# Will this change to a Trainium2 kernel pass its check?

The kernel runs 3 model parts in a row (tinystar, lstm, stablelm) on the 8 cores of one Trainium2 chip. It is written with Tile and Bass and kept as a source tree under src/, which a build step joins into one file. The check builds it, runs it in the instruction-level simulator with the race detector on, and compares the outputs with a reference. The source before the change passes.

## The change

~~~diff
--- a/src/common/order.py
+++ b/src/common/order.py
@@ -51,8 +51,9 @@
     def arrived(self, lane, tensor):
         for dma, n in self.arrivals.get(tensor.name, ()):
             lane.wait(dma, n)
-    def load(self, lane, out, in_, *tensors, engine=None):
-        n = lane.mark((engine or self.lanes.nc.sync).dma_start(out=out, in_=in_), 16)
+    def load(self, lane, out, in_, *tensors, engine=None, run=None):
+        cap = {"max_dma_last_dim": run} if run else {}
+        n = lane.mark((engine or self.lanes.nc.sync).dma_start(out=out, in_=in_, **cap), 16)
         if tensors:
             self.done(lane, *tensors)
         return n
--- a/src/common/stream.py
+++ b/src/common/stream.py
@@ -1,7 +1,7 @@
 RING = 10
 class Load:
-    def __init__(self, tensor, *copies):
-        self.tensor, self.copies, self.names = tensor, copies, [tensor.name]
+    def __init__(self, tensor, *copies, run=None):
+        self.tensor, self.copies, self.names, self.run = tensor, copies, [tensor.name], run
     def over(self, *tensors):
         self.names += [t.name for t in tensors]
         return self
@@ -36,7 +36,7 @@
             s.sp.wait(lane, lane.n)
             s.claim(s.sp, *load.names)
             for out, in_ in load.copies:
-                s.load(lane, out, in_)
+                s.load(lane, out, in_, run=load.run)
             s.hand(lane, load.tensor)
             s.arrivals.setdefault(load.tensor.name, []).append((lane, lane.n))
             self.sent += 1
--- a/src/duet.py
+++ b/src/duet.py
@@ -40,14 +40,14 @@
     def pieces(self):
         low, high = (0, 1), (2, 3)
         return (
-            (self.pump(1), self.second_drive, self.own_inputs(0), self.by_step(2), self.by_step(3), self.drive(1, low), self.turn(1)),
-            (self.pump(1), self.own_inputs(1), self.drive(1, high), self.turn(3)),
-            (self.pump(1), self.project(0), self.first_rows, self.by_step(4), self.by_step(5), self.drive(2, low), self.turn(2)),
-            (self.pump(1), self.own_inputs(2), self.drive(2, high), self.statistics, self.by_step(6), self.by_step(7), self.turn(3)),
-            (self.pump(1), self.own_inputs(3), self.turned, self.drive(3, low), self.turn(2)),
-            (self.pump(1), self.drive(3, high), self.qkv(0)),
-            (self.pump(1), self.qkv(1), self.project(1), self.turn(1)),
-            (self.pump(1), self.qkv(2), self.project(2)),
+            (self.pump(2), self.second_drive, self.own_inputs(0), self.by_step(2), self.by_step(3), self.drive(1, low), self.turn(1)),
+            (self.pump(2), self.own_inputs(1), self.drive(1, high), self.turn(1)),
+            (self.pump(2), self.project(0), self.first_rows, self.by_step(4), self.by_step(5), self.drive(2, low), self.turn(1)),
+            (self.pump(2), self.own_inputs(2), self.drive(2, high), self.statistics, self.by_step(6), self.by_step(7), self.turn(1)),
+            (self.pump(2), self.own_inputs(3), self.turned, self.drive(3, low), self.turn(1)),
+            (self.pump(2), self.drive(3, high), self.qkv(0)),
+            (self.pump(2), self.qkv(1), self.project(1)),
+            (self.pump(2), self.qkv(2), self.project(2)),
         )
     def sends(self):
         ls, sl, gather = self.ls, self.sl, self.exchange.gather
--- a/src/schedule.py
+++ b/src/schedule.py
@@ -25,7 +25,7 @@
     w_back, w_in, h0a, h0b, c0, *rest = lstm_load.loads(ins, c, ls)
     start = [c0.over(slots[6]), *rest, w_v.over(slots[6]), h0a.over(slots[0]), w_q.over(slots[0]), h0b.over(slots[1]), w_k.over(slots[1])]
     wkv, w_q1, w_o1 = second[:3]
-    return [*first, *keys[0], *keys[1], wkv, w_q1, w_o1, *second[3:9], w_back, w_in, *keys[2], *keys[3], *second[9:], *keys[4], *start,
+    return [*first, wkv, *keys[0], w_q1, w_o1, *second[3:9], w_back, w_in, *keys[1], *keys[2], *keys[3], *second[9:], *keys[4], *start,
             *(half for pair in keys[5:] for half in pair), *values, w_o]
 def run(tc, ins, outs):
     nc = tc.nc
--- a/src/stablelm/load.py
+++ b/src/stablelm/load.py
@@ -32,7 +32,7 @@
 def cache(tensors, src, parts=1):
     n = CHUNK // parts
     view = lambda b: src[b:b + n].rearrange("b h (hi lo) e -> (h hi) b (lo e)", lo=4)
-    return [Load(t, (t[:, k * n:(k + 1) * n, :], view(CHUNK * i + k * n))) for i, t in enumerate(tensors) for k in range(parts)]
+    return [Load(t, (t[:, k * n:(k + 1) * n, :], view(CHUNK * i + k * n)), run=512) for i, t in enumerate(tensors) for k in range(parts)]
 def weights(ins, p):
     view = lambda name: ins["stablelm_w_" + name].rearrange("(k p) n -> p k n", p=P)
     return [Load(t, (t[:], view(name))) for t, name in zip((*p.w, p.w_o), "qkvo")]
--- a/src/tinystar/attend.py
+++ b/src/tinystar/attend.py
@@ -1,7 +1,7 @@
 from src.common.order import Section
 from src.common.types import P, Act, Alu, Axis
 from src.tinystar.config import E, GROUPS, JT, PER, ROWS, upper
-PASS = (0, 2, 1, 3)
+PASS = (3, 1, 2, 0)
 class Attend:
     def __init__(self, s, arena, c, p, l):
         self.s, self.nc, self.arena, self.c, self.p, self.l = s, s.lanes.nc, arena, c, p, l
@@ -155,7 +155,7 @@
                     a.invert(g - 1)
                 if j == 3 and g:
                     a.divide(g - 1)
-                if j % 2 and g + 1 < GROUPS:
+                if j % 2 == 0 and g + 1 < GROUPS:
                     a.score(4 * (g + 1) + j // 2)
                     a.top(4 * (g + 1) + j // 2)
             if g + 1 < GROUPS:
--- a/src/tinystar/layers.py
+++ b/src/tinystar/layers.py
@@ -7,12 +7,12 @@
         exchange.gather(p.kvall[l][:], p.kv[:])
         if l == 0:
             start.later(lanes, arena, c, p, ins, gap, vectors)
-        attend.run(lanes, arena, c, p, l, stream, (7, 12)[l])
+        attend.run(lanes, arena, c, p, l, stream, (7, 14)[l])
         if l == 0:
             start.second_vectors(lanes, arena, c, p)
             lanes.nc.gpsimd.memset(p.qt[E:E + 1, :, :], 0.0)
             between()
         else:
             before_last()
-        ffn.run(lanes, arena, c, p, l, keys, stream, ((1, 8), (1, 12))[l])
+        ffn.run(lanes, arena, c, p, l, keys, stream, ((1, 6), (1, 12))[l])
 
--- a/src/tinystar/project.py
+++ b/src/tinystar/project.py
@@ -59,6 +59,8 @@
         keys_values(s, arena, p, l, tiles)
         s.done(s.pe, p.xn, c.ident)
         queries(s, arena, p, l, p.slots.take(), tiles)
+        if l:
+            cached.turn(s, 1)
         s.done(s.dve, p.ht, p.rstd)
         s.done(s.act, p.ht)
 
~~~

## Review

The diff adds cached.turn(s, 1) inside src/tinystar/project.py for the second layer and removes several turns from src/duet.py. This look starts at the hunk of project.py: what does cached refer to there, and what do queries, keys_values and the slots do around the new line?

~~~text
$ cat -n src/tinystar/project.py | sed -n '1,70p'
1	from src.common import norm
2	from src.common.order import Section
3	from src.common.types import P, Act, Alu
4	from src.tinystar.config import B_A, B_KV, B_Q, D, E, G_A, HALF, HEADS, KT, PER, ROWS, SCALE
5	def normed(s, arena, c, p, l, gain, bias):
6	    vec = p.vec[l]
7	    ready = norm.centre(s, p.xn[:, 0:HALF], p.x[0][:], p)
8	    ready = norm.centre(s, p.xn[:, HALF:D], p.x[1][:], p)
9	    tiles = []
10	    for h, lane in enumerate((s.dve, s.act)):
11	        ps = arena.bank16(6 + h)
12	        n = norm.turn(s, c, 6 + h, ps, [p.xn[:, k::KT] for k in range(3 * h, 3 * h + 3)], ready)
13	        lane.wait(s.pe, n)
14	        for i in range(3):
15	            k = 3 * h + i
16	            out = norm.scale(s, lane, p.ht[:, k, :], ps[:, i * P:(i + 1) * P], vec[:, gain + k:gain + k + 1], vec[:, bias + k:bias + k + 1])
17	            tiles.append((lane, out))
18	    return tiles
19	def chain(s, out, weights, p, tiles):
20	    for k in range(KT):
21	        s.pe.wait(*tiles[k])
22	        last = s.lanes.nc.tensor.matmul(out, lhsT=weights(k), rhs=p.ht[:, k, :], start=k == 0, stop=k == KT - 1)
23	    return s.pe.mark(last)
24	def keys_values(s, arena, p, l, tiles):
25	    out = arena.bank(0)[:, 0:P]
26	    n = chain(s, out, lambda k: p.wkv[l][:, k, :], p, tiles)
27	    s.dve.wait(s.pe, n)
28	    s.dve.mark(s.lanes.nc.vector.tensor_scalar(p.kv[:], out, p.vec[l][:, B_KV:B_KV + 1], None, Alu.add))
29	    s.hand(s.dve, p.kv)
30	    s.done(s.dve, arena.pairs[0])
31	    s.done(s.pe, p.wkv[l], arena.pairs[0])
32	def queries(s, arena, p, l, w, tiles):
33	    nc = s.lanes.nc
34	    for n in range(HEADS // 2):
35	        out = arena.bank(2 + n)[:, 0:P]
36	        s.claim(s.pe, 2 + n)
37	        ready = chain(s, out, lambda k: w[:, k, n * P:(n + 1) * P], p, tiles)
38	        for half, lane in enumerate((s.act, s.dve)):
39	            h, rows = 2 * n + half, slice(half * E, (half + 1) * E)
40	            dst = p.qt[0:E, h // PER, :].rearrange("p (m h i) -> p m h i", h=PER, i=ROWS)[:, :, h % PER, :]
41	            src, bias = out[rows].rearrange("p (m i) -> p m i", i=ROWS), p.vec[l][rows, B_Q + h:B_Q + h + 1]
42	            lane.wait(s.pe, ready)
43	            if half:
44	                lane.mark(nc.vector.tensor_scalar(dst, src, SCALE, bias, Alu.mult, Alu.add))
45	            else:
46	                lane.mark(nc.scalar.activation(dst, src, Act.Identity, bias=bias, scale=SCALE))
47	            s.done(lane, arena.pairs[1 + n // 2])
48	    p.slots.free(s, w)
49	    s.done(s.pe, p.ht, *arena.pairs[1:])
50	    s.done(s.dve, p.qt, p.vec[l])
51	    s.done(s.act, p.qt, p.vec[l])
52	def run(lanes, arena, c, p, l, cached):
53	    norm.power(lanes, c, p)
54	    with Section(lanes, f"project{l}") as s:
55	        if l:
56	            cached.turn(s, 3, (s.act,))
57	        tiles = normed(s, arena, c, p, l, G_A, B_A)
58	        s.done(s.dve, p.mv, p.xn, *p.x)
59	        keys_values(s, arena, p, l, tiles)
60	        s.done(s.pe, p.xn, c.ident)
61	        queries(s, arena, p, l, p.slots.take(), tiles)
62	        s.done(s.dve, p.ht, p.rstd)
63	        s.done(s.act, p.ht)
~~~

In project.run, cached is a parameter that already has turn(s, 3, (s.act,)) at line 56 before normed; queries writes arena.bank(2 + n) and claims those numbers on s.pe. From that name, this grep asks where turn and cached are defined or used in src/.

~~~text
$ grep -rnE 'def turn|\.turn\(|cached|def pump|PASS\b|after_turn|class Keys' src
src/duet.py:10:    def turn(self, n):
src/duet.py:11:        return lambda s: self.keys.turn(s, n)
src/duet.py:12:    def pump(self, n):
src/duet.py:33:    def turned(self, s):
src/duet.py:43:            (self.pump(1), self.second_drive, self.own_inputs(0), self.by_step(2), self.by_step(3), self.drive(1, low), self.turn(1)),
src/duet.py:44:            (self.pump(1), self.own_inputs(1), self.drive(1, high), self.turn(3)),
src/duet.py:45:            (self.pump(1), self.project(0), self.first_rows, self.by_step(4), self.by_step(5), self.drive(2, low), self.turn(2)),
src/duet.py:46:            (self.pump(1), self.own_inputs(2), self.drive(2, high), self.statistics, self.by_step(6), self.by_step(7), self.turn(3)),
src/duet.py:47:            (self.pump(1), self.own_inputs(3), self.turned, self.drive(3, low), self.turn(2)),
src/duet.py:49:            (self.pump(1), self.qkv(1), self.project(1), self.turn(1)),
src/duet.py:65:            self.keys.turn(s, 5)
src/duet.py:72:            self.keys.turn(s, 32 - self.keys.next)
src/tinystar/project.py:12:        n = norm.turn(s, c, 6 + h, ps, [p.xn[:, k::KT] for k in range(3 * h, 3 * h + 3)], ready)
src/tinystar/project.py:52:def run(lanes, arena, c, p, l, cached):
src/tinystar/project.py:56:            cached.turn(s, 3, (s.act,))
src/tinystar/ffn.py:44:def run(lanes, arena, c, p, l, cached, stream, loads):
src/tinystar/ffn.py:57:            cached.turn(s, 3, (s.act,))
src/tinystar/attend.py:4:PASS = (0, 2, 1, 3)
src/tinystar/attend.py:10:        self.order = [(g, m) for g in range(GROUPS) for m in PASS]
src/tinystar/attend.py:64:    def turn(self, g, j):
src/tinystar/attend.py:150:                a.turn(g, j)
src/common/norm.py:17:def turn(s, c, bank, ps, tiles, ready):
src/common/stream.py:33:    def pump(self, s, n=1):
src/lstm/start.py:5:def turned(lanes, arena, c, p, x, exchange):
src/stablelm/heads.py:10:def turned(s, arena, c, p):
src/stablelm/heads.py:15:        n = norm.turn(s, c, 6 + h, ps, [p.xn[:, k * P:(k + 1) * P] for k in range(4 * h, 4 * h + 4)], ready[h])
src/stablelm/keys.py:4:class Keys:
src/stablelm/keys.py:8:    def turn(self, s, n, lanes=None):
~~~

The grep placed the definition of turn in class Keys at src/stablelm/keys.py:8, and src/duet.py:72 turns 32 minus self.keys.next. Following that, this look asks which keys each turn reads, when it waits for their arrival, which banks it writes and which tiles it releases.

~~~text
$ cat -n src/stablelm/keys.py | sed -n '1,50p'
1	from src.common.types import P
2	from src.stablelm.config import CHUNK
3	BLOCK = 4
4	class Keys:
5	    def __init__(self, lanes, arena, c, p):
6	        self.nc, self.arena, self.c, self.p = lanes.nc, arena, c, p
7	        self.next, self.section, self.copied = 0, None, {}
8	    def turn(self, s, n, lanes=None):
9	        if self.section is not s:
10	            self.section, self.copied = s, {}
11	        nc, lanes = self.nc, lanes or (s.dve, s.act)
12	        for q in range(self.next, self.next + n):
13	            at, ps = q * BLOCK % CHUNK, self.arena.bank16(4 + q % 2)
14	            tensor = self.p.keys[q * BLOCK // CHUNK]
15	            block = tensor[:, at:at + BLOCK, :].rearrange("p b n -> p (b n)")
16	            lane = lanes[q % len(lanes)]
17	            s.arrived(s.pe, tensor)
18	            s.claim(s.pe, 4 + q % 2)
19	            if q - 2 in self.copied:
20	                s.pe.wait(*self.copied[q - 2])
21	            for i in range(8):
22	                last = nc.tensor.transpose(ps[:, i * P:(i + 1) * P], block[:, i * P:(i + 1) * P], self.c.ident[:])
23	            k = s.pe.mark(last)
24	            lane.wait(s.pe, k)
25	            self.copied[q] = (lane, lane.mark((nc.scalar.copy if lane is s.act else nc.vector.tensor_copy)(block, ps)))
26	            s.give(4 + q % 2, *self.copied[q])
27	            s.done(s.pe, tensor, self.c.ident, self.arena.pairs[2])
28	            s.done(lane, tensor, self.arena.pairs[2])
29	        self.next += n
~~~

The grep also pointed to pump at src/common/stream.py:33, whose arguments in src/duet.py the diff doubles. This look asks how pump claims a slot, what it does with lane.n before each load, and what happens when the list runs short.

~~~text
$ cat -n src/common/stream.py | sed -n '1,60p'
1	RING = 10
2	class Load:
3	    def __init__(self, tensor, *copies):
4	        self.tensor, self.copies, self.names = tensor, copies, [tensor.name]
5	    def over(self, *tensors):
6	        self.names += [t.name for t in tensors]
7	        return self
8	class Slots:
9	    def __init__(self, tensors):
10	        self.tensors, self.put, self.got = tensors, 0, 0
11	    def free(self, s, *tensors):
12	        s.hand(s.pe, *tensors)
13	        for t in tensors:
14	            s.give(t.name, s.pe)
15	    def load(self, view):
16	        self.put += 1
17	        t = self.tensors[(self.put - 1) % len(self.tensors)]
18	        return Load(t, (t[:], view))
19	    def halves(self, low, high):
20	        load = self.load(low)
21	        half = load.tensor.shape[0] // 2
22	        return Load(load.tensor, (load.tensor[0:half], low), (load.tensor[half:], high))
23	    def take(self):
24	        self.got += 1
25	        return self.tensors[(self.got - 1) % len(self.tensors)]
26	class Stream:
27	    def __init__(self, lanes):
28	        self.lanes = lanes
29	        self.rings = [lanes.dma(f"ring{i}") for i in range(RING)]
30	        self.loads, self.sent = [], 0
31	    def add(self, loads):
32	        self.loads += loads
33	    def pump(self, s, n=1):
34	        for load in self.loads[self.sent:self.sent + n]:
35	            lane = self.rings[self.sent % RING]
36	            s.sp.wait(lane, lane.n)
37	            s.claim(s.sp, *load.names)
38	            for out, in_ in load.copies:
39	                s.load(lane, out, in_)
40	            s.hand(lane, load.tensor)
41	            s.arrivals.setdefault(load.tensor.name, []).append((lane, lane.n))
42	            self.sent += 1
~~~

Keys.turn waits at lines 17-20 for arrivals, claims bank 4 + q % 2, and adds a copy wait only for q - 2 inside the same Section; pump waits for the earlier uses of its ring inside the same Section, claims every name of the load and sends. This look asks what claim, give, hand, done and arrived each wait for in src/common/order.py.

~~~text
$ cat -n src/common/order.py | sed -n '1,80p'
1	class Lane:
2	    def __init__(self, engine, sem):
3	        self.engine, self.sem, self.n, self.seen = engine, sem, 0, {}
4	    def mark(self, inst, by=1):
5	        inst.then_inc(self.sem, by)
6	        self.n += by
7	        return self.n
8	    def wait(self, other, n):
9	        if n > self.seen.get(other, 0):
10	            self.engine.wait_ge(other.sem, n)
11	            self.seen[other] = n
12	    def wait_self(self):
13	        self.wait(self, self.n)
14	class Lanes:
15	    def __init__(self, tc):
16	        nc = tc.nc
17	        self.tc, self.nc = tc, nc
18	        self.pe = Lane(nc.tensor, tc.alloc_semaphore("lane_pe"))
19	        self.act = Lane(nc.scalar, tc.alloc_semaphore("lane_act"))
20	        self.dve = Lane(nc.vector, tc.alloc_semaphore("lane_dve"))
21	        self.pool = Lane(nc.gpsimd, tc.alloc_semaphore("lane_pool"))
22	        self.sp = Lane(nc.sync, None)
23	        self.dmas = []
24	    def dma(self, name):
25	        lane = Lane(None, self.tc.alloc_semaphore(name))
26	        self.dmas.append(lane)
27	        return lane
28	class Section:
29	    def __init__(self, lanes, name):
30	        self.lanes, self.name, self.keys, self.credits, self.arrivals = lanes, name, {}, {}, {}
31	        self.ends, self.hands = {}, []
32	        self.pe, self.act, self.dve, self.pool, self.sp = lanes.pe, lanes.act, lanes.dve, lanes.pool, lanes.sp
33	    def _all(self):
34	        return [self.pe, self.act, self.dve, self.pool, self.sp, *self.lanes.dmas]
35	    def __enter__(self):
36	        for lane in self._all():
37	            lane.n, lane.seen = 0, {}
38	        self.guard = self.lanes.tc.tile_critical(name=self.name, done=self.keys)
39	        self.guard.__enter__()
40	        return self
41	    def done(self, lane, *tensors):
42	        self.ends.setdefault(lane, {}).update((t.name, t) for t in tensors)
43	    def hand(self, lane, *tensors, skip=0):
44	        self.hands.append((lane, lane.n + skip, tensors))
45	    def give(self, what, lane, n=None):
46	        self.credits.setdefault(what, []).append((lane, lane.n if n is None else n))
47	    def claim(self, lane, *what):
48	        for one in what:
49	            for other, n in self.credits.pop(one, ()):
50	                lane.wait(other, n)
51	    def arrived(self, lane, tensor):
52	        for dma, n in self.arrivals.get(tensor.name, ()):
53	            lane.wait(dma, n)
54	    def load(self, lane, out, in_, *tensors, engine=None):
55	        n = lane.mark((engine or self.lanes.nc.sync).dma_start(out=out, in_=in_), 16)
56	        if tensors:
57	            self.done(lane, *tensors)
58	        return n
59	    def __exit__(self, *args):
60	        if args[0] is None:
61	            for lane, n, tensors in self.hands:
62	                self.keys.setdefault((lane.sem, min(n, lane.n)), []).extend(t[:] for t in tensors)
63	            for lane in self._all():
64	                if lane.n:
65	                    self.keys.setdefault((lane.sem, lane.n), []).extend(t[:] for t in self.ends.get(lane, {}).values())
66	        return self.guard.__exit__(*args)
~~~

The pump and the turn counts of the diff's hunk in src/duet.py are consumed in src/duet.py, where line 65 of the grep turns 5 blocks and line 72 those left of 32. This look asks which pieces, turns and pumps each step holds, and which section turns the blocks left of the 32 at the end.

~~~text
$ cat -n src/duet.py | sed -n '1,80p'
1	from src.common import norm
2	from src.common.order import Section
3	from src.lstm import cell, project, start, steps
4	from src.stablelm import attend, heads, load, output
5	class Duet:
6	    def __init__(self, lanes, arena, c, ls, sl, keys, stream, exchange):
7	        self.lanes, self.arena, self.c, self.ls, self.sl, self.stream, self.exchange = lanes, arena, c, ls, sl, stream, exchange
8	        self.keys = keys
9	        self.own = [lanes.dma(f"own{i}") for i in range(5)]
10	    def turn(self, n):
11	        return lambda s: self.keys.turn(s, n)
12	    def pump(self, n):
13	        return lambda s: self.stream.pump(s, n)
14	    def drive(self, i, quarters, step=(0, 1)):
15	        return lambda s: cell.drive(s, self.arena, self.c, self.ls, i, quarters, step)
16	    def second_drive(self, s):
17	        s.pe.wait(s.dve, 2)
18	        self.drive(0, range(4), (1,))(s)
19	    def by_step(self, n):
20	        return lambda s: s.give(("inputs", n // 2), s.dve, cell.by_step(s, s.dve, self.ls, n // 2, n % 2))
21	    def own_inputs(self, i):
22	        def piece(s):
23	            s.sp.wait(s.dve, s.dve.n)
24	            project.own_columns(s, self.c, self.ls, i, self.own[i])
25	        return piece
26	    def project(self, i):
27	        return lambda s: project.pair(s, self.arena, self.c, self.ls, i, 7)
28	    def first_rows(self, s):
29	        project.first_rows(s, self.arena, self.c, self.ls, 6)
30	    def statistics(self, s):
31	        heads.statistics(s, self.sl)
32	        load.own_input(s, self.c, self.sl, self.own[4])
33	    def turned(self, s):
34	        heads.turned(s, self.arena, self.c, self.sl)
35	    def qkv(self, part):
36	        return lambda s: heads.project(s, self.arena, self.c, self.sl, part)
37	    def spread(self, s):
38	        n = heads.rotate(s, self.sl)
39	        heads.spread(s, self.arena, self.c, self.sl, n)
40	    def pieces(self):
41	        low, high = (0, 1), (2, 3)
42	        return (
43	            (self.pump(1), self.second_drive, self.own_inputs(0), self.by_step(2), self.by_step(3), self.drive(1, low), self.turn(1)),
44	            (self.pump(1), self.own_inputs(1), self.drive(1, high), self.turn(3)),
45	            (self.pump(1), self.project(0), self.first_rows, self.by_step(4), self.by_step(5), self.drive(2, low), self.turn(2)),
46	            (self.pump(1), self.own_inputs(2), self.drive(2, high), self.statistics, self.by_step(6), self.by_step(7), self.turn(3)),
47	            (self.pump(1), self.own_inputs(3), self.turned, self.drive(3, low), self.turn(2)),
48	            (self.pump(1), self.drive(3, high), self.qkv(0)),
49	            (self.pump(1), self.qkv(1), self.project(1), self.turn(1)),
50	            (self.pump(1), self.qkv(2), self.project(2)),
51	        )
52	    def sends(self):
53	        ls, sl, gather = self.ls, self.sl, self.exchange.gather
54	        inputs = lambda n: lambda: start.send_inputs(ls, self.exchange, n)
55	        tokens = lambda n: lambda: self.outputs.tokens(self.exchange, ls, n)
56	        rows = lambda i: lambda: self.outputs.rows(self.exchange, ls, i)
57	        return ((inputs(4), inputs(5)), (inputs(6), inputs(7)), (lambda: gather(sl.x[:], ls.first[:]),), (tokens(0), tokens(1)),
58	                (tokens(2), tokens(3), rows(0)), (tokens(4), tokens(5)), (tokens(6), tokens(7), rows(1)), (rows(2),))
59	    def run(self, x, outputs):
60	        self.outputs = outputs
61	        lanes, arena, c, ls, sl = self.lanes, self.arena, self.c, self.ls, self.sl
62	        start.turned(lanes, arena, c, ls, x, self.exchange)
63	        start.start_state(lanes, arena, c, ls)
64	        with Section(lanes, "wait") as s:
65	            self.keys.turn(s, 5)
66	        for n, (pieces, sends) in enumerate(zip(self.pieces(), self.sends())):
67	            steps.run(lanes, arena, c, ls, n, self.exchange, pieces, sends)
68	            if n == 3:
69	                norm.power(lanes, c, sl)
70	        with Section(lanes, "last_rows") as s:
71	            self.stream.pump(s, len(self.stream.loads) - self.stream.sent)
72	            self.keys.turn(s, 32 - self.keys.next)
73	            self.spread(s)
74	            self.project(3)(s)
75	        outputs.rows(self.exchange, ls, 3)
76	        outputs.store(0)
77	        with Section(lanes, "decode") as s:
78	            d = attend.Decode(s, arena, c, sl)
79	            d.prepare()
80	            for g in range(4):
~~~

The diff moves wkv and keys[1] within the list that src/schedule.py returns, and pump sends strictly in that order. This look asks what the full list is, which tensors its loads lie over, and how the layers are called.

~~~text
$ cat -n src/schedule.py | sed -n '1,80p'
1	from src.common.arena import Arena
2	from src.common.consts import Consts
3	from src.common.exchange import Exchange
4	from src.common.order import Lanes, Section
5	from src.common.stream import Stream
6	from src.duet import Duet
7	from src.outputs import PARTS, Outputs
8	from src.lstm import load as lstm_load
9	from src.lstm.config import STEPS
10	from src.lstm.plan import Plan as LstmPlan
11	from src.stablelm import load as stablelm_load
12	from src.stablelm.keys import Keys
13	from src.stablelm.plan import Plan as StablelmPlan
14	from src.tinystar import layers as tinystar
15	from src.tinystar import load as tinystar_load
16	from src.tinystar.plan import Plan as TinystarPlan
17	SENDS = 2 + STEPS + STEPS + 1 + PARTS + STEPS // 2 + 2 + 1
18	def all_loads(ins, c, ts, ls, sl):
19	    first, second = tinystar_load.loads(ins, ts, 0), tinystar_load.loads(ins, ts, 1)
20	    halves = stablelm_load.cache(sl.keys, ins["stablelm_k_past"], 2)
21	    keys = [halves[i:i + 2] for i in range(0, len(halves), 2)]
22	    values = stablelm_load.cache(sl.values, ins["stablelm_v_past"], 2)
23	    w_q, w_k, w_v, w_o = stablelm_load.weights(ins, sl)
24	    slots = ts.slots.tensors
25	    w_back, w_in, h0a, h0b, c0, *rest = lstm_load.loads(ins, c, ls)
26	    start = [c0.over(slots[6]), *rest, w_v.over(slots[6]), h0a.over(slots[0]), w_q.over(slots[0]), h0b.over(slots[1]), w_k.over(slots[1])]
27	    wkv, w_q1, w_o1 = second[:3]
28	    return [*first, *keys[0], *keys[1], wkv, w_q1, w_o1, *second[3:9], w_back, w_in, *keys[2], *keys[3], *second[9:], *keys[4], *start,
29	            *(half for pair in keys[5:] for half in pair), *values, w_o]
30	def run(tc, ins, outs):
31	    nc = tc.nc
32	    arena, lanes = Arena(nc), Lanes(tc)
33	    ts, ls, sl = TinystarPlan(arena), LstmPlan(arena), StablelmPlan(arena)
34	    outputs = Outputs(nc, outs)
35	    c = Consts(lanes, arena)
36	    stream = Stream(lanes)
37	    stream.add(all_loads(ins, c, ts, ls, sl))
38	    keys = Keys(lanes, arena, c, sl)
39	    buffers = [*(t[:] for t in (*ts.kvall, *ls.xt, *ls.state, sl.x, *sl.mixall, sl.y2all)), *outputs.buffers()]
40	    vectors = lanes.dma("sl_vectors")
41	    with Exchange(tc, SENDS, buffers) as exchange:
42	        def between():
43	            with Section(lanes, "sl_small") as s:
44	                stablelm_load.small(s, ins, sl, vectors)
45	        def before_last():
46	            with Section(lanes, "sl_columns") as s:
47	                stablelm_load.columns(s, arena, c, sl, 4)
48	        tinystar.run(lanes, arena, c, ts, stream, exchange, ins, between, before_last, keys)
49	        Duet(lanes, arena, c, ls, sl, keys, stream, exchange).run(ts.x, outputs)
50	    nc.sync.dma_start(out=outs[2][:, :], in_=sl.y2all[:].rearrange("b r n -> b (r n)"))
~~~

src/common/order.py shows claim waiting on nothing when its number has no credit, and queries gives none. Hazards: (A) the new turn over bank 4 or 5 still being read; (B) loads sent after their readers; (C) attend's changed PASS and parity; (D) the run cap; (E) bytes over slots. From project.py's import, what are HEADS and the other values in src/tinystar/config.py?

~~~text
$ grep -rnE . src/tinystar/config.py
1:LAYERS = 2
2:TOKENS, D, HEADS, E, FFN = 1024, 768, 12, 64, 3072
3:KT = D // 128
4:EPS = 1e-5
5:SCALE = 0.125
6:NEG = -1e30
7:JT = 8
8:HALF = D // 2
9:GROUPS, PER = 3, 4
10:ROWS = 32
11:G_A, B_A, G_M, B_M, B_UP, B_Q, B_KV = 0, 6, 12, 18, 24, 48, 60
12:VECTORS = 61
13:def upper(h):
14:    return h // 6, h % 6
~~~

This look follows hazard C: src/tinystar/attend.py holds PASS and the parity of the diff. How do its score, top and turn order banks, and does the new order of passes break a bank?

~~~text
$ cat -n src/tinystar/attend.py | sed -n '1,80p'
1	from src.common.order import Section
2	from src.common.types import P, Act, Alu, Axis
3	from src.tinystar.config import E, GROUPS, JT, PER, ROWS, upper
4	PASS = (0, 2, 1, 3)
5	class Attend:
6	    def __init__(self, s, arena, c, p, l):
7	        self.s, self.nc, self.arena, self.c, self.p, self.l = s, s.lanes.nc, arena, c, p, l
8	        self.scored, self.topped, self.based, self.turned, self.weighed, self.mixed = ({} for _ in range(6))
9	        self.rowed, self.inverted, self.ended = {}, {}, {}
10	        self.order = [(g, m) for g in range(GROUPS) for m in PASS]
11	        self.chunks = []
12	    def keys(self):
13	        s, nc, p, kvall = self.s, self.nc, self.p, self.p.kvall[self.l]
14	        by_tile = lambda rows: kvall[rows].rearrange("p r (j i) -> p j r i", i=16)
15	        out = lambda t, rows, j: t[rows, j:j + 4, :].rearrange("p j (r i) -> p j r i", i=16)
16	        low, high = slice(0, E), slice(E, P)
17	        for t, rows in ((p.kt, low), (p.vrow, high)):
18	            for j in (0, 4):
19	                n = s.act.mark(nc.scalar.copy(out(t, rows, j), by_tile(rows)[:, j:j + 4]))
20	            if t is p.kt:
21	                self.keyed = n
22	        s.done(s.act, p.kt, p.vrow, kvall)
23	        s.pe.wait(s.act, n)
24	        ps = self.arena.bank16(7)
25	        for j in range(JT):
26	            last = nc.tensor.transpose(ps[:, j * E:(j + 1) * E], p.vrow[high, j, :], self.c.ident[high, high])
27	        n = s.pe.mark(last)
28	        s.act.wait(s.pe, n)
29	        self.valued = s.act.mark(nc.scalar.copy(p.vt[:], ps[:, 0:JT * E].rearrange("p (j e) -> p j e", e=E)))
30	    def score(self, n):
31	        s, nc, p, (g, m) = self.s, self.nc, self.p, self.order[n]
32	        if n >= 2:
33	            s.pe.wait(s.dve, self.topped[n - 2])
34	        lhs = p.qt[:, g, m * P:(m + 1) * P]
35	        keys = p.kvall[self.l][:].rearrange("p r (j i) -> p j r i", i=16)
36	        nj = 2 * m + 2
37	        for b in range(0, nj, 4):
38	            tiles, last = min(4, nj - b), b + 4 >= nj
39	            out = self.arena.bank(b // 4 if m > 1 else 2)
40	            nc.tensor.matmul(out[:, 0:tiles * P], lhsT=lhs, rhs=keys[:, b:b + tiles], start=True, stop=not last)
41	        self.scored[n] = s.pe.mark(nc.tensor.matmul(out[:, (tiles - 2) * P:tiles * P], lhsT=self.c.ident[:], rhs=p.mask[:], start=False, stop=True))
42	    def top(self, n):
43	        s, (g, m) = self.s, self.order[n]
44	        s.dve.wait(s.pe, self.scored[n])
45	        ps = self.arena.bank(0, 2) if m > 1 else self.arena.bank(2)
46	        col = self.p.top[:, 4 * g + m:4 * g + m + 1]
47	        self.topped[n] = s.dve.mark(self.nc.vector.reduce_max(col, ps[:, 0:(2 * m + 2) * P], axis=Axis.X, negate=True))
48	    def chunk(self):
49	        n = len(self.chunks)
50	        if n >= 2:
51	            self.s.pe.wait(*self.chunks[n - 2])
52	        return self.arena.bank(4 + n % 2)
53	    def base(self, g):
54	        s, nc, p = self.s, self.nc, self.p
55	        ps = self.chunk()[E:E + 1, :]
56	        s.pe.wait(s.dve, self.topped[4 * g + 3])
57	        for m in range(4):
58	            last = nc.tensor.matmul(ps[:, m * P:(m + 1) * P], lhsT=p.top[:, 4 * g + m:4 * g + m + 1], rhs=self.c.ident[:], start=m == 0,
59	                                    stop=m == 3, skip_group_check=True)
60	        n = s.pe.mark(last)
61	        s.dve.wait(s.pe, n)
62	        self.based[g] = s.dve.mark(nc.vector.tensor_copy(p.qt[E:E + 1, g, :], ps))
63	        self.chunks.append((s.dve, self.based[g]))
64	    def turn(self, g, j):
65	        s, nc, p = self.s, self.nc, self.p
66	        first = j // 2 * P
67	        ps = self.chunk()[:, 0:512 - first]
68	        s.pe.wait(s.act, self.keyed)
69	        s.pe.wait(s.dve, self.based[g])
70	        nc.tensor.matmul(ps, lhsT=p.kt[:, j, :], rhs=p.qt[:, g, first:], start=True, stop=False)
71	        mask = p.maskt[:, j % 2].rearrange("p m n -> p (m n)")[:, 0:512 - first]
72	        self.turned[g, j] = s.pe.mark(nc.tensor.matmul(ps, lhsT=self.c.ident[:], rhs=mask, start=False, stop=True))
73	        self.chunks.append(None)
74	    def weigh(self, g, j):
75	        s, p, n = self.s, self.p, 8 * g + j
76	        bank = 4 + (len(self.chunks) - 1) % 2
77	        s.act.wait(s.pe, self.turned[g, j])
78	        if n >= 4:
79	            s.act.wait(s.pe, self.mixed[divmod(n - 4, 8)])
80	        cols = 512 - j // 2 * P
~~~

The second half of src/tinystar/attend.py holds the loop of the diff's second hunk in that file. Which score, top and turn happens at which j, and where does the pump of 12 or 14 loads stand?

~~~text
$ cat -n src/tinystar/attend.py | sed -n '81,160p'
81	        self.weighed[g, j] = s.act.mark(self.nc.scalar.activation(p.pt[n % 4][:, 0:cols], self.arena.bank(bank)[:, 0:cols], Act.Exp))
82	        self.chunks[-1] = (s.act, self.weighed[g, j])
83	    def mix(self, g, j):
84	        s, nc, p, n = self.s, self.nc, self.p, 8 * g + j
85	        s.pe.wait(s.act, self.weighed[g, j])
86	        if j == 0:
87	            s.pe.wait(s.act, self.valued)
88	            if g >= 2:
89	                s.pe.wait(s.dve, self.ended[g - 2])
90	            if g:
91	                s.pe.wait(s.dve, self.inverted[g - 1])
92	        first, weights = j // 2, p.pt[n % 4]
93	        out = self.arena.bank(6 + g % 2)[0:E, first * P:]
94	        nc.tensor.matmul(out, lhsT=p.vt[:, j, :], rhs=weights[:, 0:512 - first * P], start=j == 0, stop=j == JT - 1, skip_group_check=True)
95	        for m in range(first, 4):
96	            last = nc.tensor.matmul(self.arena.bank(3)[:, m:m + 1], lhsT=weights[:, (m - first) * P:(m - first + 1) * P], rhs=p.ones[:, 0:1],
97	                                    start=j == 0 and m == 0, stop=j == JT - 1, skip_group_check=True)
98	        self.mixed[g, j] = s.pe.mark(last)
99	    def invert(self, g):
100	        s, nc, p = self.s, self.nc, self.p
101	        s.dve.wait(s.pe, self.mixed[g, JT - 1])
102	        self.inverted[g] = s.dve.mark(nc.vector.reciprocal(p.inv[:], self.arena.bank(3)[:, 0:4]))
103	        if g:
104	            s.dve.wait(s.pe, self.rowed[g - 1])
105	        s.dve.wait_self()
106	        for m in range(4):
107	            n = s.dve.mark(nc.vector.tensor_scalar(p.diag[:, m, :], self.c.ident[:], p.inv[:, m:m + 1], None, Alu.mult))
108	        self.diagonal = n
109	    def divide(self, g):
110	        s, nc, p = self.s, self.nc, self.p
111	        ps = self.arena.bank(6 + g % 2)
112	        s.pe.wait(s.dve, self.diagonal)
113	        for m in range(4):
114	            last = nc.tensor.matmul(ps[E:P, m * P:(m + 1) * P], lhsT=p.ones[:], rhs=p.diag[:, m, :], start=m == 0, stop=m == 3, skip_group_check=True)
115	        self.rowed[g] = s.pe.mark(last)
116	        s.act.wait(s.pe, self.rowed[g])
117	        if g:
118	            s.act.wait(s.dve, self.ended[g - 1])
119	        s.dve.wait(s.act, s.act.mark(nc.scalar.copy(p.wide[:], ps[E:P, :])))
120	        view = lambda t: t.rearrange("p (m h i) -> p h m i", h=PER, i=ROWS)
121	        heads = [upper(4 * g + h) for h in range(PER)]
122	        for u in sorted({u for u, _ in heads}):
123	            h0, n = [u for u, _ in heads].index(u), sum(v == u for v, _ in heads)
124	            k = heads[h0][1]
125	            for i in range(n):
126	                out = p.mix[u * E:(u + 1) * E, k + i, :].rearrange("p (m i) -> p m i", i=ROWS)
127	                s.dve.mark(nc.vector.tensor_tensor(out, view(ps[0:E, :])[:, h0 + i], view(p.wide[:])[:, h0 + i], Alu.mult))
128	        self.ended[g] = s.dve.n
129	    def finish(self):
130	        s, p, (b01, b23, b45, b67) = self.s, self.p, self.arena.pairs
131	        s.done(s.pe, p.qt, p.kt, p.kvall[self.l], p.vrow, p.vt, p.top, p.mask, p.maskt, self.c.ident, *p.pt, b01, b23, b45, b67)
132	        s.done(s.pe, p.ones, p.diag)
133	        s.done(s.act, p.vt, p.wide, *p.pt, b45, b67)
134	        s.done(s.dve, p.qt, p.mix, p.top, p.inv, p.diag, p.wide, b01, b23, b45, b67)
135	def run(lanes, arena, c, p, l, stream, loads):
136	    with Section(lanes, f"attend{l}") as s:
137	        a = Attend(s, arena, c, p, l)
138	        a.score(0)
139	        s.sp.wait(s.pe, a.scored[0])
140	        stream.pump(s, loads)
141	        a.top(0)
142	        for n in range(1, 4):
143	            a.score(n)
144	            a.top(n)
145	            if n == 1:
146	                a.keys()
147	        a.base(0)
148	        for g in range(GROUPS):
149	            for j in range(JT):
150	                a.turn(g, j)
151	                a.weigh(g, j)
152	                if j:
153	                    a.mix(g, j - 1)
154	                if j == 0 and g:
155	                    a.invert(g - 1)
156	                if j == 3 and g:
157	                    a.divide(g - 1)
158	                if j % 2 and g + 1 < GROUPS:
159	                    a.score(4 * (g + 1) + j // 2)
160	                    a.top(4 * (g + 1) + j // 2)
~~~

Config gives HEADS 12, so queries fills banks 2 to 7, both 4 and 5 included. In attend, m above 1 uses banks 0 and 1, others bank 2, so PASS 3, 1, 2, 0 still alternates under the n - 2 wait. The printed lines end before line 161. Hazard D: where does lib/concourse name max_dma_last_dim?

~~~text
$ grep -rnE max_dma_last_dim lib/concourse
(library or docs, not printed)
~~~

The grep pointed to lib/concourse/bass_core_rust.pyi:749, bass_primitives_rust.pyi:410 and mybir.pyi:508 and 530: max_dma_last_dim exists there, but the effect of 512 was not shown. For hazard A, which claim and order.py leave without a wait, the question is whether docs/ says the race detector covers PSUM accesses.

~~~text
$ grep -rnE '[Rr]ace|tile_critical' docs
(library or docs, not printed)
~~~

The docs lines did not show whether the race detector covers PSUM; the check runs with it on. Hazard A rests on src lines already read: queries reads banks 4 and 5 on s.act and s.dve without a give, and the new turn writes one of them. B, D and E stay partly open. Does the check on the changed kernel report a data race in project1?

## Verdict

1. The change reorders loads and turns, changes attend's passes, caps a DMA dimension and adds cached.turn(s, 1) after queries in project1. 2. Before, turn(s, 3) at project.py:56 came first. It gave credits for banks 4 and 5 (keys.py:26), and queries claimed them at project.py:36. 3. HEADS is 12, so queries writes banks 2 to 7, and s.act and s.dve read each bank at lines 42-46. Queries gives no credit for a bank. 4. The new turn claims 4 + q % 2, but order.py:47-50 pops credits, so none remains after queries. The q - 2 wait names a copy of the first three turns, marked on s.act before the queries reads. Credits for 6 and 7, if any, also carry counts from before queries. Hence no s.pe wait in those lines covers the last reads of bank 4 or 5, whichever parity q has. The transposes overwrite PSUM that s.act and s.dve may still be reading. 5. PASS 3, 1, 2, 0 still alternates banks 0-1 with bank 2 under attend.py:32-33, and even j keeps j // 2; attend's printed lines close that. 6. Open: the pump(2) values loads over memory not read, the 512 cap's effect (the argument exists in lib), the other sections' bank 4 and 5 parity, and readers against the reordered loads. These weigh less than step 4. Outcome: data race, likely reported in project1.

Forecast: data race.

## The check

~~~text
tile_stack_tinystar_lstm_stablelm.py: 33 modules, 1515 lines
E   concourse.bass_interp.WorkerRaceCondition: Worker process crashed during simulation: 1 (exit code 1), 2 (exit code 1), 3 (exit code 1), 4 (exit code 1), 5 (exit code 1), 6 (exit code 1), 7 (exit code 1), 8 (exit code 1)
E   Worker 1 raised bass_rust.PsumBankConflict: PSUM bank conflict (core 0): PE WRITE(banks45) and the earlier Activation READ(banks45) both use PSUM bank 5, partitions 0-31, and nothing orders them: the earlier instruction is Activation instruction #91 and engine PE is only synchronized with Activation instructions through #87. Two engines may not access one 2048-byte PSUM bank within the same 32-partition quadrant at the same time, reads included and whether or not their bytes overlap (here partitions 0-63 on Activation and 0-127 on PE): the bank is one single-ported RAM per partition and the hardware does not arbitrate. On trn2 the NEFF runs to completion and NRT reports TRAINIUM_NC_ERROR_TYPE_PSUM_COLLISION (NRT_EXEC_COMPLETED_WITH_ERR, code 1004), a colliding read can return corrupted data and a colliding Activation or DVE write is mostly dropped; measured for every pairing of a PE write, an Activation read or write and a DVE read or write in one block, clean across quadrants and across banks. Order the two with a semaphore wait, or put them on different banks. (neuron-cc's sche
E   Prior Instruction I-1284 : ACT Activation wait:S[lane_pe]>=103 out=[dt.bfloat16@timed_kernel/ts_qt_102_set+576:[[1536, 64], [128, 4], [1, 32]]] in=[dt.float32@banks45_set+512:[[1024, 64], [1, 128]], dt.float32@timed_kernel/ts_vec1_130_set+54:[[61, 64], [1, 1]], 0.125, 0] func=ActivationFunctionType.Identity  update:S[lane_act]++1 layer=timed_kernel
E   Current Instruction I-1307 :  PE Matmult out=[dt.bfloat16@banks45_set+1024:[[2048, 128], [1, 128]]] in=[dt.bfloat16@timed_kernel/ident_237_set:[[128, 128], [1, 128]], dt.bfloat16@timed_kernel/sl_k0_191_set+3072:[[4096, 128], [1, 128]]] start_tensor_calc=True stop_tensor_calc=True is_transpose=True tile_size=(128, 128) tile_position=(0, 0)  layer=timed_kernel
E   Prior READ AP: PhysicalAccessPattern(ap=[[1024, 64], [1, 128]], offset=512, dtype=dt.float32, dynamic_ap_info=None, memref='banks45', memsetref='banks45_set', shape_register=None, bass_ap=None)
E   Current WRITE AP: PhysicalAccessPattern(ap=[[2048, 128], [1, 128]], offset=1024, dtype=dt.bfloat16, dynamic_ap_info=None, memref='banks45', memsetref='banks45_set', shape_register=None, bass_ap=None)
E   Prior Instruction Traceback:
E     File "test_sim_stack_tinystar_lstm_stablelm.py", line 1161, in test_tile_stack_tinystar_lstm_stablelm
E       _rtest()
E     File "test_sim_stack_tinystar_lstm_stablelm.py", line 867, in test_tile_stack_tinystar_lstm_stablelm
E       _ret = tile_stack_tinystar_lstm_stablelm_kernel(tc, ins, outs)
E     File "src/main.py:9, in tile_stack_tinystar_lstm_stablelm_kernel
E       schedule__run(tc, ins, outs)
E     File "src/schedule.py:48, in schedule__run
E       tinystar_layers__run(lanes, arena, c, ts, stream, exchange, ins, between, before_last, keys)
E     File "src/tinystar/layers.py:6, in tinystar_layers__run
E       tinystar_project__run(lanes, arena, c, p, l, keys)
E     File "src/tinystar/project.py:61, in tinystar_project__run
E       tinystar_project__queries(s, arena, p, l, p.slots.take(), tiles)
E     File "src/tinystar/project.py:46, in tinystar_project__queries
E       lane.mark(nc.scalar.activation(dst, src, common_types__Act.Identity, bias=bias, scale=tinystar_config__SCALE))
E   Current Instruction Traceback:
E     File "test_sim_stack_tinystar_lstm_stablelm.py", line 1161, in test_tile_stack_tinystar_lstm_stablelm
E       _rtest()
E     File "test_sim_stack_tinystar_lstm_stablelm.py", line 867, in test_tile_stack_tinystar_lstm_stablelm
E       _ret = tile_stack_tinystar_lstm_stablelm_kernel(tc, ins, outs)
E     File "src/main.py:9, in tile_stack_tinystar_lstm_stablelm_kernel
E       schedule__run(tc, ins, outs)
E     File "src/schedule.py:48, in schedule__run
E       tinystar_layers__run(lanes, arena, c, ts, stream, exchange, ins, between, before_last, keys)
E     File "src/tinystar/layers.py:6, in tinystar_layers__run
E       tinystar_project__run(lanes, arena, c, p, l, keys)
E     File "src/tinystar/project.py:63, in tinystar_project__run
E       cached.turn(s, 1)
E     File "src/stablelm/keys.py:22, in turn
E       last = nc.tensor.transpose(ps[:, i * common_types__P:(i + 1) * common_types__P], block[:, i * common_types__P:(i + 1) * common_types__P], self.c.ident[:])
E   (The other workers' errors are in this exception's `raised`, and on stderr.)
1 failed
~~~

## Finding the cause

The check did report it: PE at project.py:63 writes bank 5 while the Activation read of project.py:46 has no order, known through #87 only. One possible cure gives a credit for each read on the lane that made it. Before that, which other sections claim or give bank numbers that the moved turns use, in particular those of the pieces of src/duet.py?

~~~text
$ grep -rnE '\.(claim|give)\(|def (claim|give)' src
src/duet.py:20:        return lambda s: s.give(("inputs", n // 2), s.dve, cell.by_step(s, s.dve, self.ls, n // 2, n % 2))
src/tinystar/project.py:36:        s.claim(s.pe, 2 + n)
src/tinystar/ffn.py:24:        s.claim(s.pe, bank)
src/common/norm.py:18:    s.claim(s.pe, bank)
src/common/stream.py:14:            s.give(t.name, s.pe)
src/common/stream.py:37:            s.claim(s.sp, *load.names)
src/common/order.py:45:    def give(self, what, lane, n=None):
src/common/order.py:47:    def claim(self, lane, *what):
src/lstm/project.py:10:    s.claim(s.pe, bank)
src/lstm/project.py:23:    s.give(bank, s.act, s.act.mark(nc.scalar.copy(p.y1[i][:].rearrange("p t u -> p (t u)"), ps)))
src/lstm/project.py:31:    s.claim(s.pe, bank)
src/lstm/project.py:34:    s.give(bank, s.dve, s.dve.mark(nc.vector.tensor_copy(p.first[:], ps)))
src/lstm/cell.py:18:    s.claim(s.pe, ("inputs", i), ("gates", i % 2))
src/lstm/cell.py:46:    s.give(("gates", i % 2), s.act, tan)
src/stablelm/attend.py:73:        s.claim(s.pe, 4 + g)
src/stablelm/heads.py:20:        s.give(6 + h, lane)
src/stablelm/heads.py:26:    s.claim(s.pe, bank)
src/stablelm/heads.py:33:    s.give(bank, lane, lane.mark(do(p.qkv[:, cols], ps)))
src/stablelm/heads.py:77:        s.claim(s.pe, 6 + u)
src/stablelm/heads.py:88:        s.give(6 + u, lane)
src/stablelm/heads.py:90:    s.claim(s.pe, 6)
src/stablelm/heads.py:92:    s.give(6, s.dve, regroup(s, p, arena.bank(6), p.stat[:, 7, :], p.stat[:, 0, :], 0))
src/stablelm/keys.py:18:            s.claim(s.pe, 4 + q % 2)
src/stablelm/keys.py:26:            s.give(4 + q % 2, *self.copied[q])
~~~

The message names the unordered pair and the count 87, and does not speak of the step sections. From the diff, turn counts in src/duet.py change the parity of bank 4 + q % 2 there. This look asks which lines of src/ place work on a numbered PSUM bank.

~~~text
$ grep -rnE 'arena\.(bank|bank16|pairs)\b' src
src/tinystar/start.py:21:    ps = arena.bank16(6)[:, 0:2 * P]
src/tinystar/start.py:29:    s.done(s.act, p.maskt, arena.pairs[3])
src/tinystar/start.py:30:    s.done(s.pe, arena.pairs[3])
src/tinystar/start.py:48:        s.done(s.pe, arena.pairs[2], c.ident)
src/tinystar/start.py:49:        s.done(s.dve, arena.pairs[2])
src/tinystar/start.py:59:        s.done(s.pe, arena.pairs[2], c.ident)
src/tinystar/start.py:60:        s.done(s.dve, arena.pairs[2])
src/tinystar/project.py:11:        ps = arena.bank16(6 + h)
src/tinystar/project.py:25:    out = arena.bank(0)[:, 0:P]
src/tinystar/project.py:30:    s.done(s.dve, arena.pairs[0])
src/tinystar/project.py:31:    s.done(s.pe, p.wkv[l], arena.pairs[0])
src/tinystar/project.py:35:        out = arena.bank(2 + n)[:, 0:P]
src/tinystar/project.py:47:            s.done(lane, arena.pairs[1 + n // 2])
src/tinystar/project.py:49:    s.done(s.pe, p.ht, *arena.pairs[1:])
src/tinystar/ffn.py:10:        cols, out = slice(h * HALF, (h + 1) * HALF), arena.bank(2 + h)[:, 0:HALF]
src/tinystar/ffn.py:32:                last = nc.tensor.matmul(arena.bank(bank)[:, i * P:(i + 1) * P], lhsT=w[:, k, :], rhs=p.ht[:, k, :], start=k == 0, stop=k == KT - 1)
src/tinystar/ffn.py:40:            n = s.act.mark(nc.scalar.activation(p.hid[:, t, :], arena.bank(bank)[:, i * P:(i + 1) * P], Act.Gelu_apprx_tanh,
src/tinystar/ffn.py:45:    pairs = arena.pairs
src/tinystar/attend.py:24:        ps = self.arena.bank16(7)
src/tinystar/attend.py:39:            out = self.arena.bank(b // 4 if m > 1 else 2)
src/tinystar/attend.py:45:        ps = self.arena.bank(0, 2) if m > 1 else self.arena.bank(2)
src/tinystar/attend.py:52:        return self.arena.bank(4 + n % 2)
src/tinystar/attend.py:81:        self.weighed[g, j] = s.act.mark(self.nc.scalar.activation(p.pt[n % 4][:, 0:cols], self.arena.bank(bank)[:, 0:cols], Act.Exp))
src/tinystar/attend.py:93:        out = self.arena.bank(6 + g % 2)[0:E, first * P:]
src/tinystar/attend.py:96:            last = nc.tensor.matmul(self.arena.bank(3)[:, m:m + 1], lhsT=weights[:, (m - first) * P:(m - first + 1) * P], rhs=p.ones[:, 0:1],
src/tinystar/attend.py:102:        self.inverted[g] = s.dve.mark(nc.vector.reciprocal(p.inv[:], self.arena.bank(3)[:, 0:4]))
src/tinystar/attend.py:111:        ps = self.arena.bank(6 + g % 2)
src/tinystar/attend.py:130:        s, p, (b01, b23, b45, b67) = self.s, self.p, self.arena.pairs
src/tinystar/load.py:27:    ps = arena.bank16(bank)[:, 0:n]
src/lstm/start.py:14:            ps = arena.bank16(6 + h)
src/lstm/start.py:21:            src = arena.bank16(6 + h)[:, 0:half].rearrange("p (f i) -> p f i", i=P)[:, :, FIRST_I:].rearrange("p f (s b) -> p f s b", b=PER)
src/lstm/start.py:24:        s.done(s.act, p.y0, arena.pairs[3])
src/lstm/start.py:25:        s.done(s.dve, p.y0, arena.pairs[3])
src/lstm/start.py:26:        s.done(s.pe, p.y0, c.ident, arena.pairs[3])
src/lstm/start.py:34:        ps = arena.bank16(4)
src/lstm/start.py:40:        ps = arena.bank16(5)
src/lstm/start.py:47:        s.done(s.pe, *p.h0, p.c0, p.b_row, c.ident, arena.pairs[2])
src/lstm/start.py:48:        s.done(s.dve, p.h0t, arena.pairs[2])
src/lstm/start.py:49:        s.done(s.act, p.cell[0], p.b_own, arena.pairs[2])
src/lstm/project.py:9:    ps = arena.bank(bank)[:, 0:2 * SEQS]
(81 lines in all)
~~~

The second grep was cut at 40 of 81 lines; it shows ffn.py using arena.bank(bank) at lines 32 and 40, and the first grep shows a claim at line 24. The new turn shifts ffn1's three blocks from q 3 to q 4 onward if project1's three are the first. Does ffn.py guard both parities of banks 4 and 5?

~~~text
$ cat -n src/tinystar/ffn.py | sed -n '1,75p'
1	from src.common import norm
2	from src.common.order import Section
3	from src.common.types import P, Act, Alu
4	from src.tinystar.config import B_M, B_UP, D, EPS, FFN, G_M, HALF, KT
5	from src.tinystar.project import normed
6	UP_BANKS = (4, 5, 0, 1, 4, 5)
7	def residual(s, arena, c, p, l, lhs, weights, row, ready):
8	    nc, n = s.lanes.nc, 6 * len(weights)
9	    for h in range(2):
10	        cols, out = slice(h * HALF, (h + 1) * HALF), arena.bank(2 + h)[:, 0:HALF]
11	        for k in range(n):
12	            ready(k)
13	            s.arrived(s.pe, weights[k // 6])
14	            nc.tensor.matmul(out, lhsT=lhs[:, k, :], rhs=weights[k // 6][:, k % 6, cols], start=k == 0, stop=False)
15	        bias = p.rows[l][:, row + cols.start:row + cols.stop]
16	        m = s.pe.mark(nc.tensor.matmul(out, lhsT=c.ones[:, 0:P], rhs=bias, start=False, stop=True))
17	        s.dve.wait(s.pe, m)
18	        s.dve.mark(nc.vector.tensor_tensor(p.x[h][:], p.x[h][:], out, Alu.add))
19	        s.dve.wait_self()
20	        s.dve.mark(nc.vector.bn_stats(p.st[:, h, :], p.x[h][:]))
21	def up(s, arena, p, l, weights, tiles):
22	    nc, groups = s.lanes.nc, []
23	    for g, bank in enumerate(UP_BANKS):
24	        s.claim(s.pe, bank)
25	        if g >= 4:
26	            s.pe.wait(s.act, groups[g - 4])
27	        for i in range(4):
28	            t = 4 * g + i
29	            w = weights[t // 6][:, :, t % 6::6]
30	            for k in range(KT):
31	                s.pe.wait(*tiles[k])
32	                last = nc.tensor.matmul(arena.bank(bank)[:, i * P:(i + 1) * P], lhsT=w[:, k, :], rhs=p.ht[:, k, :], start=k == 0, stop=k == KT - 1)
33	            if i == 3 or t % 6 == 5:
34	                n = s.pe.mark(last)
35	            if t % 6 == 5:
36	                p.slots.free(s, weights[t // 6])
37	        s.act.wait(s.pe, n)
38	        for i in range(4):
39	            t = 4 * g + i
40	            n = s.act.mark(nc.scalar.activation(p.hid[:, t, :], arena.bank(bank)[:, i * P:(i + 1) * P], Act.Gelu_apprx_tanh,
41	                                                bias=p.vec[l][:, B_UP + t:B_UP + t + 1]))
42	        groups.append(n)
43	    return groups
44	def run(lanes, arena, c, p, l, cached, stream, loads):
45	    pairs = arena.pairs
46	    with Section(lanes, f"out{l}") as s:
47	        w_o = p.slots.take()
48	        residual(s, arena, c, p, l, p.mix, [w_o], 0, lambda k: None)
49	        p.slots.free(s, w_o)
50	        stream.pump(s, loads[0])
51	        norm.finish_stats(s, p, EPS)
52	        s.done(s.pe, p.mix, p.rows[l], c.ones, pairs[1])
53	        s.done(s.dve, pairs[1], *p.x)
54	    norm.power(lanes, c, p)
55	    with Section(lanes, f"ffn{l}") as s:
56	        if l:
57	            cached.turn(s, 3, (s.act,))
58	        tiles = normed(s, arena, c, p, l, G_M, B_M)
59	        s.done(s.dve, p.mv, p.xn)
60	        ups = [p.slots.take() for _ in range(4)]
61	        groups = up(s, arena, p, l, ups, tiles)
62	        s.done(s.pe, p.ht, p.xn, pairs[0], pairs[2], pairs[3])
63	        s.done(s.act, p.ht, p.hid, p.vec[l], pairs[0], pairs[2], pairs[3])
64	        stream.pump(s, loads[1])
65	        downs = [p.slots.take() for _ in range(4)]
66	        residual(s, arena, c, p, l, p.hid, downs, D, lambda k: s.pe.wait(s.act, groups[k // 4]))
67	        p.slots.free(s, *downs)
68	        s.done(s.pe, p.hid, p.rows[l], pairs[1], c.ident, c.ones)
69	        norm.finish_stats(s, p, EPS)
70	        s.done(s.dve, p.ht, p.vec[l], pairs[1], pairs[3], *p.x)
~~~

The first grep shows src/stablelm/heads.py claiming and giving banks at lines 20 to 33, within the pieces whose turns the diff thins out. Which banks do turned and project use, and does a turn of either parity in the same section meet a read without a credit?

~~~text
$ cat -n src/stablelm/heads.py | sed -n '1,50p'
1	from src.common import norm
2	from src.common.types import P, Act, Alu, Axis
3	from src.stablelm.config import BATCH, E, EPS, GROUPS, HALF, HEADS, KT, OWN, PER, ROT
4	def halves(p):
5	    x = p.x[:].rearrange("b r n -> b (r n)")
6	    return [x[:, h * 512:(h + 1) * 512] for h in range(2)]
7	def statistics(s, p):
8	    norm.stats(s, halves(p), p, EPS)
9	    s.done(s.dve, p.x)
10	def turned(s, arena, c, p):
11	    ready = [norm.centre(s, p.xn[:, h * 512:(h + 1) * 512], x, p) for h, x in enumerate(halves(p))]
12	    s.done(s.dve, p.mv, p.rstd, p.xn, p.x)
13	    for h, lane in enumerate((s.dve, s.act)):
14	        ps = arena.bank16(6 + h)
15	        n = norm.turn(s, c, 6 + h, ps, [p.xn[:, k * P:(k + 1) * P] for k in range(4 * h, 4 * h + 4)], ready[h])
16	        lane.wait(s.pe, n)
17	        for k in (*range(4 * h, 4 * h + 4), *range(8 + 4 * h, 12 + 4 * h)):
18	            i = k % 4
19	            norm.scale(s, lane, p.ht[:, k, :], ps[:, i * P:(i + 1) * P], p.vec[:, k:k + 1], p.vec[:, KT + k:KT + k + 1])
20	        s.give(6 + h, lane)
21	        s.done(lane, p.ht, p.vec, arena.pairs[3])
22	    s.done(s.pe, p.xn, c.ident, arena.pairs[3])
23	def project(s, arena, c, p, n):
24	    nc = s.lanes.nc
25	    bank, cols = 6 + n % 2, slice(n * OWN, (n + 1) * OWN)
26	    s.claim(s.pe, bank)
27	    ps = arena.bank(bank)[:, 0:OWN]
28	    for k in range(KT):
29	        nc.tensor.matmul(ps, lhsT=p.ht[:, k, :], rhs=p.w[n][:, k, :], start=k == 0, stop=False)
30	    k = s.pe.mark(nc.tensor.matmul(ps, lhsT=c.ones[:, 0:P], rhs=p.bias[:, cols], start=False, stop=True))
31	    lane, do = (s.dve, nc.vector.tensor_copy) if n % 2 else (s.act, nc.scalar.copy)
32	    lane.wait(s.pe, k)
33	    s.give(bank, lane, lane.mark(do(p.qkv[:, cols], ps)))
34	    s.done(s.pe, p.ht, p.w[n], p.bias, c.ones, arena.pairs[3])
35	    s.done(lane, p.qkv, arena.pairs[3])
36	def rotate(s, p):
37	    nc = s.lanes.nc
38	    x = p.qkv[:, 0:2 * OWN].rearrange("p (h t r) -> p h t r", h=2 * HEADS, r=ROT)[:, :, 0:2, :]
39	    a, b = (p.rot[:, i, :].rearrange("p (h t r) -> p h t r", t=2, r=ROT) for i in range(2))
40	    s.dve.mark(nc.vector.tensor_tensor(a, x, p.cs[:, 0:2, :].unsqueeze(1).to_broadcast([P, 2 * HEADS, 2, ROT]), Alu.mult))
41	    for t in range(2):
42	        one = p.cs[:, 2 + t:3 + t, :].to_broadcast([P, 2 * HEADS, ROT])
43	        s.dve.mark(nc.vector.tensor_tensor(b[:, :, t, :], x[:, :, 1 - t, :], one, Alu.mult))
44	    s.dve.wait_self()
45	    n = s.dve.mark(nc.vector.tensor_tensor(x, a, b, Alu.add))
46	    s.dve.wait_self()
47	    q, k = p.qkv[:, 0:OWN], p.qkv[:, OWN:2 * OWN]
48	    s.dve.mark(nc.vector.tensor_tensor(k, q, k, Alu.mult))
49	    s.dve.wait_self()
50	    s.dve.mark(nc.vector.tensor_reduce(p.stat[:, 7, :], k.rearrange("p (h e) -> p h e", e=E), axis=Axis.X, op=Alu.add))
~~~

The same grep shows src/lstm/cell.py claiming gates and inputs rather than bank numbers. Since the first step's turn may now have the other parity, the question is which banks drive and the gates of cell.py write, and whether banks 4 and 5 are among them.

~~~text
$ cat -n src/lstm/cell.py | sed -n '1,60p'
1	from src.common.types import P, Act, Alu
2	from src.lstm.config import CELL, FORGET, FT, IN, KT, OUT, PER, PITCH, SEQS
3	def gates_of(arena, i):
4	    return arena.bank(2 * (i % 2), 2)
5	def fold(s, p):
6	    both = p.w_in[:, 0:2, :]
7	    s.dve.mark(s.lanes.nc.vector.tensor_tensor(both, both, p.w_in[:, FT:KT, :], Alu.add))
8	    s.done(s.dve, p.w_in)
9	def by_step(s, lane, p, i, t):
10	    src = p.xt[2 * i + t]
11	    view = src[:].rearrange("p r (f b) -> p f b r", f=FT)
12	    do = {s.dve: s.lanes.nc.vector.tensor_copy, s.act: s.lanes.nc.scalar.copy, s.pool: s.lanes.nc.gpsimd.tensor_copy}[lane]
13	    n = lane.mark(do(p.xs[i][:, t].rearrange("p f (b r) -> p f b r", r=8), view))
14	    s.done(lane, p.xs[i], src)
15	    return n
16	def drive(s, arena, c, p, i, quarters, steps=(0, 1)):
17	    nc, gates = s.lanes.nc, gates_of(arena, i)
18	    s.claim(s.pe, ("inputs", i), ("gates", i % 2))
19	    for q in quarters:
20	        out = gates[:, q * PITCH + steps[0] * SEQS:q * PITCH + (steps[-1] + 1) * SEQS]
21	        for k in range(FT):
22	            nc.tensor.matmul(out, lhsT=p.w_in[:, k, q * P:(q + 1) * P], rhs=p.xs[i][:, steps[0]:steps[-1] + 1, k, :], start=i > 0 and q % 2 == 0 and k == 0, stop=False,
23	                             skip_group_check=True)
24	        last = nc.tensor.matmul(out, lhsT=p.b_in[:, q * P:(q + 1) * P], rhs=c.ones[:, 0:len(steps) * SEQS], start=False, stop=False,
25	                                skip_group_check=True)
26	    s.pe.mark(last)
27	    s.done(s.pe, p.w_in, p.b_in, p.xs[i], c.ones, arena.pairs[i % 2])
28	def back(s, arena, p, i, t, state):
29	    nc, gates = s.lanes.nc, gates_of(arena, i)
30	    for q in (IN, FORGET, OUT, CELL):
31	        at = q * PITCH + t * SEQS
32	        for k in range(KT):
33	            last = nc.tensor.matmul(gates[:, at:at + SEQS], lhsT=p.w_back[:, k, q * P:(q + 1) * P], rhs=state[:, k, :], start=i + t == 0 and q % 2 == 0 and k == 0,
34	                                    stop=k == KT - 1, skip_group_check=True)
35	            if q == IN and k == 0:
36	                first = s.pe.mark(last)
37	    s.done(s.pe, p.w_back, arena.pairs[i % 2])
38	    return first, s.pe.mark(last)
39	def advance(s, arena, p, i, t, ready):
40	    nc, gates = s.lanes.nc, gates_of(arena, i)
41	    view = gates.rearrange("p (q n) -> p q n", n=PITCH)[:, :, t * SEQS:(t + 1) * SEQS]
42	    old, new = p.cell[t], p.cell[1 - t]
43	    s.act.wait(s.pe, ready)
44	    sig = s.act.mark(nc.scalar.activation(p.gate[:, 0:3, :], view[:, 0:3, :], Act.Sigmoid))
45	    tan = s.act.mark(nc.scalar.activation(p.gate[:, CELL, :], view[:, CELL, :], Act.Tanh))
46	    s.give(("gates", i % 2), s.act, tan)
47	    s.hand(s.act, arena.pairs[i % 2])
48	    s.dve.wait(s.act, sig)
49	    s.dve.mark(nc.vector.tensor_tensor(p.prod[:, 1, :], p.gate[:, FORGET, :], old[:], Alu.mult))
50	    s.dve.wait(s.act, tan)
51	    s.dve.mark(nc.vector.tensor_tensor(p.prod[:, 0, :], p.gate[:, IN, :], p.gate[:, CELL, :], Alu.mult))
52	    s.dve.wait_self()
53	    n = s.dve.mark(nc.vector.tensor_tensor(new[:], p.prod[:, 0, :], p.prod[:, 1, :], Alu.add))
54	    s.act.wait(s.dve, n)
55	    n = s.act.mark(nc.scalar.activation(p.prod[:, 0, :], new[:], Act.Tanh))
56	    s.dve.wait(s.act, n)
57	    s.hand(s.act, p.gate, p.prod, new)
58	    s.dve.mark(nc.vector.tensor_tensor(p.send[t][:], p.gate[:, OUT, :], p.prod[:, 0, :], Alu.mult))
59	    s.hand(s.dve, p.send[t])
60	    s.hand(s.dve, p.gate, p.prod, *p.cell, skip=1)
~~~

The diff pumps two loads per step, so values arrive in earlier sections than before. The plan of src/stablelm places them, as src/schedule.py names sl.values. Which lines of src/ place values, keys and the slots in memory?

~~~text
$ grep -rnE 'self\.(keys|values|slots|w|w_o|k_c|v_c)\b.*=|tensor\(|offset|def (place|sbuf|under|tile)' src
src/main.py:8:def tile_stack_tinystar_lstm_stablelm_kernel(tc, ins, outs):
src/duet.py:8:        self.keys = keys
src/outputs.py:8:        self.y0 = nc.dram_tensor("y0all", [P, 8, D], BF16, addr_space="Shared")
src/outputs.py:9:        self.y1 = [nc.dram_tensor(f"y1all{i}", [SEQS, 8, 2 * P], BF16, addr_space="Shared") for i in range(STEPS // 2)]
src/tinystar/plan.py:41:        self.slots = Slots([ring.take(f"ts_w{i}", [P, 6, D], BF16) for i in range(7)])
src/tinystar/ffn.py:18:        s.dve.mark(nc.vector.tensor_tensor(p.x[h][:], p.x[h][:], out, Alu.add))
src/tinystar/attend.py:127:                s.dve.mark(nc.vector.tensor_tensor(out, view(ps[0:E, :])[:, h0 + i], view(p.wide[:])[:, h0 + i], Alu.mult))
src/tinystar/out.py:6:        self.every = nc.dram_tensor("ts_out_every", [P, 8, D], BF16)
src/common/norm.py:14:    lanes.nc.gpsimd.tensor_tensor(p.rstd[:], p.rstd[:], c.minus_half[:], Alu.pow)
src/common/arena.py:27:        self.slab = nc.alloc_sbuf_tensor("arena", [P, END + 32], U8)
src/common/arena.py:28:        self.pairs = [nc.alloc_psum_tensor(f"banks{2 * i}{2 * i + 1}", [P, 1024], F32) for i in range(4)]
src/common/arena.py:29:    def place(self, name, shape, dtype, at):
src/common/arena.py:30:        return self.nc.alloc_sbuf_tensor_at(name, list(shape), dtype, offset=self.base + at)
src/common/order.py:30:        self.lanes, self.name, self.keys, self.credits, self.arrivals = lanes, name, {}, {}, {}
src/lstm/project.py:15:    n = s.dve.mark(nc.vector.scalar_tensor_tensor(p.yt[:].rearrange("p t b -> p (t b)"), ps, p.b_own[:, 0:1],
src/lstm/cell.py:7:    s.dve.mark(s.lanes.nc.vector.tensor_tensor(both, both, p.w_in[:, FT:KT, :], Alu.add))
src/lstm/cell.py:49:    s.dve.mark(nc.vector.tensor_tensor(p.prod[:, 1, :], p.gate[:, FORGET, :], old[:], Alu.mult))
src/lstm/cell.py:51:    s.dve.mark(nc.vector.tensor_tensor(p.prod[:, 0, :], p.gate[:, IN, :], p.gate[:, CELL, :], Alu.mult))
src/lstm/cell.py:53:    n = s.dve.mark(nc.vector.tensor_tensor(new[:], p.prod[:, 0, :], p.prod[:, 1, :], Alu.add))
src/lstm/cell.py:58:    s.dve.mark(nc.vector.tensor_tensor(p.send[t][:], p.gate[:, OUT, :], p.prod[:, 0, :], Alu.mult))
src/build.py:89:            self.edits.append((n.lineno, n.col_offset, n.end_col_offset, new))
src/build.py:95:                self.edit(n.lineno, n.col_offset, n.id, new)
src/build.py:103:                        self.edits.append((a.lineno, a.col_offset, a.end_col_offset, f"{a.name} as {self.prefix}{short}"))
src/build.py:105:                        self.edits.append((a.lineno, a.col_offset, a.end_col_offset, f"{a.name}, {short} as {self.prefix}{short}"))
src/build.py:108:            self.edits.append((n.lineno, n.col_offset, n.end_col_offset, "global " + ", ".join(self.prefix + x for x in n.names)))
src/build.py:112:            self.edit(n.lineno, line.index(n.name.encode(), line.index(b"class " if isinstance(n, ast.ClassDef) else b"def ", n.col_offset) + 4), n.name, self.prefix + n.name)
src/build.py:181:    def place(name):
src/stablelm/output.py:13:        s.dve.mark(nc.vector.tensor_tensor(p.y2[rows, :], p.xown[rows, :], ps, Alu.add))
src/stablelm/plan.py:16:        self.w = [arena.region("ring", skip=skip * KB).take(f"sl_w{n}", [P, KT, OWN], BF16) for n, skip in (("q", 0), ("k", 9), ("v", 54))]
src/stablelm/plan.py:17:        self.w_o = arena.region("ring", skip=9 * KB).take("sl_w_o", [P, KT, OWN], BF16)
src/stablelm/plan.py:19:        self.keys = [keys.take(f"sl_k{i}", [P, CHUNK, RUN], BF16) for i in range(BATCH // CHUNK)]
src/stablelm/plan.py:20:        self.values = [arena.region(name, skip=skip).take(f"sl_v{i}", [P, CHUNK, RUN], BF16) for i, (name, skip) in enumerate(VALUES)]
src/stablelm/attend.py:53:        s.dve.mark(nc.vector.tensor_tensor(col(4), col(3), col(2), Alu.add))
src/stablelm/attend.py:58:        s.dve.mark(nc.vector.tensor_tensor(col(5), col(2), col(4), Alu.mult))
src/stablelm/attend.py:111:        s.dve.mark(nc.vector.tensor_tensor(heads(p.mix32[rows, :]), new, p.stat[rows, 6, :].unsqueeze(2).to_broadcast([64, HEADS, E]), Alu.mult))
src/stablelm/attend.py:114:        n = s.dve.mark(nc.vector.tensor_tensor(p.mixb[rows, :], p.mix32[rows, :], ps, Alu.add))
src/stablelm/heads.py:40:    s.dve.mark(nc.vector.tensor_tensor(a, x, p.cs[:, 0:2, :].unsqueeze(1).to_broadcast([P, 2 * HEADS, 2, ROT]), Alu.mult))
src/stablelm/heads.py:43:        s.dve.mark(nc.vector.tensor_tensor(b[:, :, t, :], x[:, :, 1 - t, :], one, Alu.mult))
src/stablelm/heads.py:45:    n = s.dve.mark(nc.vector.tensor_tensor(x, a, b, Alu.add))
src/stablelm/heads.py:48:    s.dve.mark(nc.vector.tensor_tensor(k, q, k, Alu.mult))
(41 lines in all)
~~~

ffn.py shows turn on s.act at line 57 and up claiming bank 4 or 5 at line 24, so either parity is credited; heads.project uses banks 6 and 7, drive banks 0 to 3. The grep pointed to src/stablelm/plan.py:16-20. Over which regions do VALUES lie, now that two loads go per step?

~~~text
$ cat -n src/stablelm/plan.py | sed -n '1,50p'
1	from src.common.types import BF16, F32, P
2	from src.stablelm.config import BATCH, CHUNK, GROUPS, HALF, HEADS, KT, OWN, PER, ROT, RUN
3	KB = 1024
4	VALUES = (("ring", 18 * KB), ("ring", 27 * KB), ("ring", 36 * KB), ("ring", 45 * KB), ("raw", 0), ("ring", 0), ("ring", 54 * KB), ("raw", 8 * KB))
5	class Plan:
6	    def __init__(self, arena):
7	        const = arena.region("const", skip=14 * KB + 512)
8	        self.rows = const.take("sl_rows", [2 * KT, P], BF16)
9	        self.vec = const.take("sl_vec", [P, 2 * KT], F32)
10	        self.bias = const.take("sl_bias", [1, 3 * OWN], BF16)
11	        self.cs16 = const.take("sl_cs16", [P, 4, ROT], BF16)
12	        self.cs = const.take("sl_cs", [P, 4, ROT], F32)
13	        self.stack = const.take("sl_stack", [P, OWN // HEADS], BF16)
14	        self.place = const.take("sl_place", [P, PER], F32)
15	        self.quarter = const.take("sl_quarter", [P, GROUPS], F32)
16	        self.w = [arena.region("ring", skip=skip * KB).take(f"sl_w{n}", [P, KT, OWN], BF16) for n, skip in (("q", 0), ("k", 9), ("v", 54))]
17	        self.w_o = arena.region("ring", skip=9 * KB).take("sl_w_o", [P, KT, OWN], BF16)
18	        keys = arena.region("keys")
19	        self.keys = [keys.take(f"sl_k{i}", [P, CHUNK, RUN], BF16) for i in range(BATCH // CHUNK)]
20	        self.values = [arena.region(name, skip=skip).take(f"sl_v{i}", [P, CHUNK, RUN], BF16) for i, (name, skip) in enumerate(VALUES)]
21	        early = arena.region("act")
22	        self.x = early.take("sl_x", [P, 8, P], BF16)
23	        self.xown = early.take("sl_xown", [P, OWN], BF16)
24	        self.st = early.take("sl_st", [P, 2, 6], F32)
25	        self.mv = early.take("sl_mv", [P, 2], F32)
26	        self.rstd = early.take("sl_rstd", [P, 1], F32)
27	        self.stat = early.take("sl_stat", [P, 8, GROUPS], F32)
28	        early = arena.region("act", skip=3 * KB)
29	        self.qkv = early.take("sl_qkv", [P, 3 * OWN], F32)
30	        self.rot = early.take("sl_rot", [P, 2, 8 * 2 * ROT], F32)
31	        self.qd = early.take("sl_qd", [P, HEADS, P], BF16)
32	        self.qx = early.take("sl_qx", [P, 8, BATCH], BF16)
33	        self.xn = arena.region("act", skip=43904).take("sl_xn", [P, HALF], BF16)
34	        late = arena.region("act", skip=12 * KB)
35	        self.quarters = late.take("sl_quarters", [P, GROUPS, P], F32)
36	        self.turned = late.take("sl_turned", [P, GROUPS, P], F32)
37	        self.back = late.take("sl_back", [P, GROUPS, P], BF16)
38	        self.weights = late.take("sl_weights", [P, GROUPS, P], BF16)
39	        self.px = [late.take(f"sl_px{g}", [P, 2, 8, PER], BF16) for g in range(GROUPS)]
40	        self.y2all = late.take("sl_y2all", [P, 8, OWN], BF16)
41	        self.ht = arena.region("act", skip=26112).take("sl_ht", [P, KT, P], BF16)
42	        late = arena.region("act", skip=26112)
43	        self.m1 = late.take("sl_m1", [P, HEADS, P], BF16)
44	        self.mix32 = late.take("sl_mix32", [P, OWN], F32)
45	        self.mixb = late.take("sl_mixb", [P, OWN], BF16)
46	        self.mixt = [late.take(f"sl_mixt{i}", [P, 2, P // 2], BF16) for i in range(2)]
47	        self.y2 = late.take("sl_y2", [P, OWN], BF16)
48	        self.conv = late.take("sl_conv", [P, 2, P], F32)
49	        self.mixall = [late.take(f"sl_mixall{i}", [P, 8, 2, P // 2], BF16) for i in range(2)]
~~~

src/stablelm/plan.py takes its regions from the arena, whose place and banks were grepped at src/common/arena.py:27-30. Which byte ranges do the region names stand for, so that values loaded earlier can be compared with tensors still being read?

~~~text
$ cat -n src/common/arena.py | sed -n '1,50p'
1	from src.common.types import BF16, F32, P, U8
2	KB = 1024
3	SIZES = {F32: 4, BF16: 2, U8: 1}
4	REGIONS = {
5	    "const": (0, 17 * KB),
6	    "act": (17 * KB, 47616),
7	    "ring": (17 * KB + 47616, 63 * KB),
8	    "raw": (80 * KB + 47616, 16 * KB),
9	    "keys": (96 * KB + 47616, 64 * KB),
10	}
11	END = 160 * KB + 47616
12	class Region:
13	    def __init__(self, arena, name, start, size):
14	        self.arena, self.name, self.at, self.end = arena, name, start, start + size
15	    def take(self, name, shape, dtype):
16	        size = SIZES[dtype]
17	        for n in shape[1:]:
18	            size *= n
19	        at = self.at
20	        self.at += -(-size // 32) * 32
21	        assert self.at <= self.end, f"{name} ends {self.at - self.end} bytes behind region {self.name}"
22	        return self.arena.place(name, shape, dtype, at)
23	class Arena:
24	    def __init__(self, nc):
25	        self.nc = nc
26	        self.base = -(-nc.sbuf_base // 32) * 32
27	        self.slab = nc.alloc_sbuf_tensor("arena", [P, END + 32], U8)
28	        self.pairs = [nc.alloc_psum_tensor(f"banks{2 * i}{2 * i + 1}", [P, 1024], F32) for i in range(4)]
29	    def place(self, name, shape, dtype, at):
30	        return self.nc.alloc_sbuf_tensor_at(name, list(shape), dtype, offset=self.base + at)
31	    def region(self, name, skip=0):
32	        start, size = REGIONS[name]
33	        return Region(self, name, start + skip, size - skip)
34	    def bank(self, i, n=1):
35	        first = i % 2 * 512
36	        return self.pairs[i // 2][:, first:first + 512 * n]
37	    def bank16(self, i, n=1):
38	        return self.bank(i, n).bitcast(BF16)
~~~

For the same comparison, which other tensors of src/ are taken from a region by name, in the plan of tinystar?

~~~text
$ grep -rnE 'region\(|\.take\(' src
src/duet.py:94:                    d.take(g)
src/tinystar/start.py:33:    gap = arena.region("act", skip=36 * 1024).take("gap", [P, 2 * P], F32)
src/tinystar/project.py:61:        queries(s, arena, p, l, p.slots.take(), tiles)
src/tinystar/plan.py:6:        act = arena.region("act")
src/tinystar/plan.py:7:        self.x = [act.take(f"ts_x{h}", [P, D // 2], F32) for h in range(2)]
src/tinystar/plan.py:8:        self.kvall = [act.take("ts_kvall0", [P, 8, P], BF16)]
src/tinystar/plan.py:9:        self.wkv = [act.take("ts_wkv0", [P, KT, P], BF16)]
src/tinystar/plan.py:10:        act = arena.region("act", skip=12 * 1024)
src/tinystar/plan.py:11:        self.kvall.append(act.take("ts_kvall1", [P, 8, P], BF16))
src/tinystar/plan.py:12:        self.wkv.append(act.take("ts_wkv1", [P, KT, P], BF16))
src/tinystar/plan.py:13:        self.xn = act.take("ts_xn", [P, D], BF16)
src/tinystar/plan.py:14:        self.ht = act.take("ts_ht", [P, KT, P], BF16)
src/tinystar/plan.py:15:        self.qt = act.take("ts_qt", [P, GROUPS, 512], BF16)
src/tinystar/plan.py:16:        self.kt = act.take("ts_kt", [P, JT, P], BF16)
src/tinystar/plan.py:17:        self.kv = act.take("ts_kv", [P, P], BF16)
src/tinystar/plan.py:18:        self.vrow = act.take("ts_vrow", [P, JT, P], BF16)
src/tinystar/plan.py:19:        self.vt = act.take("ts_vt", [P, JT, E], BF16)
src/tinystar/plan.py:20:        self.st = act.take("ts_st", [P, 2, 6], F32)
src/tinystar/plan.py:21:        self.mv = act.take("ts_mv", [P, 2], F32)
src/tinystar/plan.py:22:        self.rstd = act.take("ts_rstd", [P, 1], F32)
src/tinystar/plan.py:23:        self.top = act.take("ts_top", [P, 12], BF16)
src/tinystar/plan.py:24:        self.pt = [act.take(f"ts_pt{i}", [P, 512], BF16) for i in range(4)]
src/tinystar/plan.py:25:        self.ones = act.take("ts_ones", [P, E], BF16)
src/tinystar/plan.py:26:        self.inv = act.take("ts_inv", [P, 4], F32)
src/tinystar/plan.py:27:        self.diag = act.take("ts_diag", [P, 4, P], BF16)
src/tinystar/plan.py:28:        self.wide = act.take("ts_wide", [E, 512], F32)
src/tinystar/plan.py:29:        self.mix = act.take("ts_mix", [P, KT, P], BF16)
src/tinystar/plan.py:30:        self.hid = act.take("ts_hid", [P, FFN // P, P], BF16)
src/tinystar/plan.py:31:        const = arena.region("const", skip=2048)
src/tinystar/plan.py:32:        self.mask = const.take("ts_mask", [P, 2 * P], BF16)
src/tinystar/plan.py:33:        late = arena.region("act", skip=43904)
src/tinystar/plan.py:35:        self.maskt = late.take("ts_maskt", [P, 2, 4, P], BF16)
src/tinystar/plan.py:36:        self.rows = [const.take(f"ts_rows{l}", [1, 2 * D], BF16) for l in range(LAYERS)]
src/tinystar/plan.py:37:        self.vrows = [const.take(f"ts_vrows{l}", [VECTORS - B_Q, P], BF16) for l in range(LAYERS)]
src/tinystar/plan.py:38:        self.vec16 = [const.take(f"ts_vec16{l}", [P, B_Q], BF16) for l in range(LAYERS)]
src/tinystar/plan.py:39:        self.vec = [const.take(f"ts_vec{l}", [P, VECTORS], F32) for l in range(LAYERS)]
src/tinystar/plan.py:40:        ring = arena.region("ring")
src/tinystar/plan.py:41:        self.slots = Slots([ring.take(f"ts_w{i}", [P, 6, D], BF16) for i in range(7)])
src/tinystar/ffn.py:47:        w_o = p.slots.take()
src/tinystar/ffn.py:60:        ups = [p.slots.take() for _ in range(4)]
(121 lines in all)
~~~

sl_v5 lies at ring 0 over sl_wq and sl_v6 at ring 54 KB over sl_wv, which qkv(0) and qkv(2) read in later pieces, so a load of either ahead of its piece would overwrite weights still to be read. How many loads precede them: which pumps exist, and how many Loads does src/lstm/load.py return?

~~~text
$ grep -rnE '\.pump\(|Load\(|\.halves\(|slots\.load|stream\.pump|tinystar\.run|return \[' src
src/duet.py:13:        return lambda s: self.stream.pump(s, n)
src/duet.py:43:            (self.pump(2), self.second_drive, self.own_inputs(0), self.by_step(2), self.by_step(3), self.drive(1, low), self.turn(1)),
src/duet.py:44:            (self.pump(2), self.own_inputs(1), self.drive(1, high), self.turn(1)),
src/duet.py:45:            (self.pump(2), self.project(0), self.first_rows, self.by_step(4), self.by_step(5), self.drive(2, low), self.turn(1)),
src/duet.py:46:            (self.pump(2), self.own_inputs(2), self.drive(2, high), self.statistics, self.by_step(6), self.by_step(7), self.turn(1)),
src/duet.py:47:            (self.pump(2), self.own_inputs(3), self.turned, self.drive(3, low), self.turn(1)),
src/duet.py:48:            (self.pump(2), self.drive(3, high), self.qkv(0)),
src/duet.py:49:            (self.pump(2), self.qkv(1), self.project(1)),
src/duet.py:50:            (self.pump(2), self.qkv(2), self.project(2)),
src/duet.py:71:            self.stream.pump(s, len(self.stream.loads) - self.stream.sent)
src/outputs.py:11:        return [self.y0[:, :, :], *(t[:, :, :] for t in self.y1)]
src/tinystar/start.py:39:        stream.pump(s, 2)
src/tinystar/ffn.py:50:        stream.pump(s, loads[0])
src/tinystar/ffn.py:64:        stream.pump(s, loads[1])
src/tinystar/attend.py:140:        stream.pump(s, loads)
src/tinystar/load.py:10:    return Load(p.wkv[l], (p.wkv[l][:, :, 0:E], view("tinystar_w_k")), (p.wkv[l][:, :, E:P], view("tinystar_w_v")))
src/tinystar/load.py:42:    loads = [p.slots.load(view("tinystar_w_q")), p.slots.halves(w_o[0], w_o[1])]
src/tinystar/load.py:43:    return loads + [p.slots.load(up[:, :, b * D:(b + 1) * D]) for b in range(4)] + [p.slots.load(down[b]) for b in range(4)]
src/tinystar/load.py:45:    return [key_value_weights(ins, p, l), *blocks(ins, p, l)]
src/schedule.py:28:    return [*first, wkv, *keys[0], w_q1, w_o1, *second[3:9], w_back, w_in, *keys[1], *keys[2], *keys[3], *second[9:], *keys[4], *start,
src/schedule.py:48:        tinystar.run(lanes, arena, c, ts, stream, exchange, ins, between, before_last, keys)
src/common/stream.py:18:        return Load(t, (t[:], view))
src/common/stream.py:22:        return Load(load.tensor, (load.tensor[0:half], low), (load.tensor[half:], high))
src/common/order.py:34:        return [self.pe, self.act, self.dve, self.pool, self.sp, *self.lanes.dmas]
src/lstm/load.py:7:    return Load(w, *((w[:, :, q * P:(q + 1) * P], view[:, g, bass.ds(pid, 1), :, :].rearrange("p c k u -> p (c k) u")) for q, g in enumerate(GATES)))
src/lstm/load.py:12:    b_in = Load(p.b_in, *((p.b_in[:, q * P:(q + 1) * P], bias[:, g, bass.ds(c.pid, 1), :].rearrange("o c u -> o (c u)")) for q, g in enumerate(GATES)))
src/lstm/load.py:16:    h0 = [Load(t, (t[:], ins["lstm_h0"][:, i * HID // 2:(i + 1) * HID // 2])) for i, t in enumerate(p.h0)]
src/lstm/load.py:17:    return [gate_columns(c.pid, p.w_back, ins["lstm_w_back"]), gate_columns(c.pid, p.w_in, ins["lstm_w_in"]), *h0, Load(p.c0, (p.c0[:], c0)),
src/lstm/load.py:18:            Load(p.b_row, (p.b_row[:], b_row)), b_in, Load(p.w_own, (p.w_own[:], w_own))]
src/build.py:152:        return [x.decode() for x in lines]
src/stablelm/load.py:35:    return [Load(t, (t[:, k * n:(k + 1) * n, :], view(CHUNK * i + k * n)), run=512) for i, t in enumerate(tensors) for k in range(parts)]
src/stablelm/load.py:38:    return [Load(t, (t[:], view(name))) for t, name in zip((*p.w, p.w_o), "qkvo")]
src/stablelm/heads.py:6:    return [x[:, h * 512:(h + 1) * 512] for h in range(2)]
~~~

The grep shows that start.py:39 pumps 2, and lstm/load.py:17-18 leaves three rest entries beside c0, so 2 + 7 + 1 + 6 + 14 + 1 + 12 = 43 loads stand before the steps, through w_k. Sixteen more reach 59, the second half of sl_v4; sl_v5 and sl_v6 come later. What lies under sl_v4 at raw 0 was not read. Does a credit per reader in queries cure the bank conflict?

PsumBankConflict names bank 5: the Activation read of project.py:46 (instruction #91) and the PE transpose of keys.py:22, called from project.py:63, where PE is synchronized with Activation only through #87. Queries fills banks 2 to 7 and lets s.act and s.dve read each, but leaves no credit for a bank. Its own claim at line 36 pops the credits that the three earlier blocks gave for 4 and 5. The added cached.turn(s, 1) then claims its bank with no credit left, and its q - 2 copy is an s.act mark from before queries. So PE overwrites bank 5 without waiting for either reader. The line of the change that set it off is cached.turn(s, 1) after queries; before, no turn followed queries in that Section.

~~~diff
--- a/src/tinystar/project.py
+++ b/src/tinystar/project.py
@@ -44,6 +44,7 @@
                 lane.mark(nc.vector.tensor_scalar(dst, src, SCALE, bias, Alu.mult, Alu.add))
             else:
                 lane.mark(nc.scalar.activation(dst, src, Act.Identity, bias=bias, scale=SCALE))
+            s.give(2 + n, lane)
             s.done(lane, arena.pairs[1 + n // 2])
     p.slots.free(s, w)
     s.done(s.pe, p.ht, *arena.pairs[1:])
~~~

The two credits per bank make the late turn's claim wait on s.act and s.dve, so the conflict on bank 5 in project1 should go away. The rest likely passes; the largest doubt is sl_v4 at raw 0, which is now loaded in the last step and whose neighbours were not read.

~~~text
tile_stack_tinystar_lstm_stablelm.py: 33 modules, 1516 lines
Relative error of output 0 in the simulator: 4.693e-03
Relative error of output 1 in the simulator: 4.977e-03
Relative error of output 2 in the simulator: 6.113e-03
1 passed
~~~

## Why

In src/tinystar/project.py the change adds cached.turn(s, 1) after queries, in the same Section. There s.act and s.dve read banks 2 to 7, but queries gave no bank credit, and its claim at line 36 had popped those left on banks 4 and 5 by the first turn. The claim at src/stablelm/keys.py:18 found none, and the check raised PsumBankConflict on bank 5: PE's transpose against Activation's read #91, with PE synchronized with Activation only through #87. With s.give(2 + n, lane) after each read and the rest of the change kept, the check passed; the message names only the Activation read, so the runs do not isolate the DVE credit. To carry away: here the late turn's claim failed while the bank's readers gave no credit, and held once each gave one.

Read before the verdict: src/tinystar/project.py:1-70, src/stablelm/keys.py:1-50, src/common/stream.py:1-60, src/common/order.py:1-80, src/duet.py:1-80, src/schedule.py:1-80, src/tinystar/attend.py:1-80, src/tinystar/attend.py:81-160.
